# Will this change to a Trainium2 kernel pass its check?

The kernel runs 3 model parts in a row (qwen306, citri, f5) on the 8 cores of one Trainium2 chip. It is written with Tile and Bass and kept as a source tree under src/, which a build step joins into one file. The check builds it, runs it in the instruction-level simulator with the race detector on, and compares the outputs with a reference. The source before the change passes.

## The change

~~~diff
--- a/src/f5/attention.py
+++ b/src/f5/attention.py
@@ -28,19 +28,18 @@
         out.append(q)
     v = ctx.sb("f5_v", [P, TT, P], BF16, plan.V)
     nc.scalar.copy(v, vs)
-    turned = [rotated(ctx, i, q) for i, q in enumerate(out)]
-    warm.matmuls(ctx, 9, 7)
-    return (*turned, v)
-def rotated(ctx, i, q):
-    nc, kept = ctx.nc, ctx.kept
-    swapped = ctx.bank(f"f5_swap{i}", [P, T], F32, 2 + i)
-    nc.tensor.matmul(swapped, kept["perm"], q, start=True, stop=True)
-    a, b = (ctx.sb(f"f5_rope{x}{i}", [P, T], BF16, plan.TMP + 1024 * j) for j, x in enumerate("ab"))
-    nc.vector.tensor_tensor(a, q, kept["f5_cos"], ALU.mult)
-    nc.vector.tensor_tensor(b, swapped, kept["f5_sin"], ALU.mult)
-    r = ctx.sb(f"f5_r{i}", [P, T], BF16, plan.QR + 1024 * i)
+    return (*rotated(ctx, out), v)
+def rotated(ctx, qk):
+    nc, kept, shape = ctx.nc, ctx.kept, [P, 2, T]
+    swapped = ctx.bank("f5_swapped", shape, F32, 2)
+    a, b, r = (ctx.sb(f"f5_rope_{n}", shape, BF16, at) for n, at in (("a", plan.TMP), ("b", plan.TMP + 2048), ("r", plan.QR)))
+    for i, x in enumerate(qk):
+        nc.tensor.matmul(swapped[:, i, :], kept["perm"], x, start=True, stop=True)
+        nc.vector.tensor_tensor(a[:, i, :], x, kept["f5_cos"], ALU.mult)
+    warm.matmuls(ctx, 8, 7)
+    nc.vector.tensor_tensor(b, swapped, kept["f5_sin"].unsqueeze(1).to_broadcast(shape), ALU.mult)
     nc.vector.tensor_tensor(r, a, b, ALU.add)
-    return r
+    return r[:, 0, :], r[:, 1, :]
 class Attention:
     def __init__(self, ctx):
         self.ctx, (self.q, self.k, self.v) = ctx, project(ctx)
@@ -72,11 +71,9 @@
         rows = slice(HD * h, HD * h + HD)
         for j in range(TT if i == TT - 1 else 0):
             self.ctx.nc.tensor.matmul(self.mix_bank[rows, :], self.v[:, j, rows], self.pts[h][:, j, :], start=j == 0, stop=j == TT - 1)
-    def warm(self, n):
-        warm.matmuls(self.ctx, 1, 7)
     def run(self):
-        stages = [(2, self.normalize), (0, self.scores), (0, self.shift), (1, self.exponents), (2, self.turn)]
-        pipeline.run(2 * TT, stages + [(0, self.warm), (2, self.evacuate), (3, self.mix)])
+        stages = [(3, self.normalize), (0, self.scores), (1, self.shift), (2, self.exponents), (3, self.turn)]
+        pipeline.run(2 * TT, stages + [(4, self.evacuate), (5, self.mix)])
         send = self.ctx.sb("f5_mix_send", [P, T], BF16, plan.MIXS)
         self.ctx.nc.scalar.activation(send, self.mix_bank, ACT.Identity, bias=self.ctx.kept["qkv_bias"][:, 2:3])
         return send
--- a/src/f5/plan.py
+++ b/src/f5/plan.py
@@ -1,7 +1,7 @@
 from src.common.arena import WORK
 TRIG = WORK + 59648
 COS = TRIG + 3072
-WEFF = WORK + 15360
+WEFF = WORK + 17408
 N1 = WORK + 28 * 1024
 Y1T = N1 + 960
 LANDING = WORK
@@ -9,7 +9,7 @@
 QK = WORK + 8192
 QR = QK + 2048
 TMP = QR + 2048
-V = TMP + 2048
+V = TMP + 4096
 PROB = WORK + 44 * 1024
 PT = PROB + 3072
 MIXS = PT + 8192
~~~

## Review

The diff reshapes rotated, the stage offsets in Attention.run and the offsets in src/f5/plan.py. This look starts at the first hunk's file: what tiles, banks and per-iteration tile slots does src/f5/attention.py use around the changed lines?

~~~text
$ cat -n src/f5/attention.py | sed -n '1,80p'
1	from src.citri.config import OWN
2	from src.common import pipeline, softmax, turn, warm
3	from src.common.base import ACT, ALU, BF16, F32, P
4	from src.f5 import enter, plan
5	from src.f5.config import HD, KN, SCALE, T, TT
6	def project(ctx):
7	    nc, w, bias, full = ctx.nc, ctx.kept["w_eff"], ctx.kept["qkv_bias"], T // OWN
8	    edge = full * OWN
9	    qk = [ctx.bank(f"f5_qk{i}", [P, T], F32, i) for i in range(2)]
10	    vs = ctx.bank("f5_v_sum", [P, TT, P], F32, 4)
11	    def add(out, lhs, rhs, k, first):
12	        nc.tensor.matmul(out, lhs, rhs, start=k == 0 and first, stop=k == KN - 1, skip_group_check=True)
13	    for half, by_core in enumerate(ctx.kept["n_by_core"]):
14	        tiles = range(3 * half, 3 * half + 3)
15	        for i in range(2):
16	            for k in tiles:
17	                lhs = w[:, k, P * i : P * i + P]
18	                add(qk[i][:, :edge], lhs, by_core[:, :full, k % 3, :], k, True)
19	                add(qk[i][:, edge:], lhs, by_core[:, full, k % 3, : T - edge], k, False)
20	        n = enter.side_by_side(ctx, half)
21	        for i in range(TT):
22	            for k in tiles:
23	                add(vs[:, i, :], n[:, k % 3, P * i : P * i + P], w[:, k, 2 * P :], k, i == 0)
24	    out = []
25	    for i in range(2):
26	        q = ctx.sb(f"f5_q{i}", [P, T], BF16, plan.QK + 1024 * i)
27	        nc.scalar.activation(q, qk[i], ACT.Identity, bias=bias[:, i : i + 1], scale=1.0 if i else SCALE)
28	        out.append(q)
29	    v = ctx.sb("f5_v", [P, TT, P], BF16, plan.V)
30	    nc.scalar.copy(v, vs)
31	    turned = [rotated(ctx, i, q) for i, q in enumerate(out)]
32	    warm.matmuls(ctx, 9, 7)
33	    return (*turned, v)
34	def rotated(ctx, i, q):
35	    nc, kept = ctx.nc, ctx.kept
36	    swapped = ctx.bank(f"f5_swap{i}", [P, T], F32, 2 + i)
37	    nc.tensor.matmul(swapped, kept["perm"], q, start=True, stop=True)
38	    a, b = (ctx.sb(f"f5_rope{x}{i}", [P, T], BF16, plan.TMP + 1024 * j) for j, x in enumerate("ab"))
39	    nc.vector.tensor_tensor(a, q, kept["f5_cos"], ALU.mult)
40	    nc.vector.tensor_tensor(b, swapped, kept["f5_sin"], ALU.mult)
41	    r = ctx.sb(f"f5_r{i}", [P, T], BF16, plan.QR + 1024 * i)
42	    nc.vector.tensor_tensor(r, a, b, ALU.add)
43	    return r
44	class Attention:
45	    def __init__(self, ctx):
46	        self.ctx, (self.q, self.k, self.v) = ctx, project(ctx)
47	        self.mix_bank = ctx.bank("f5_mix", [P, T], F32, 6)
48	        self.small = ctx.sb("f5_att_small", [P, 2 * TT, 4], F32, plan.SMALL)
49	        self.pts = [ctx.sb(f"f5_pt{h}", [P, TT, T], BF16, plan.PT + 4096 * h) for h in range(2)]
50	        self.s, self.prob, self.turned = {}, {}, {}
51	    def scores(self, n):
52	        h, i = divmod(n, TT)
53	        rows = slice(HD * h, HD * h + HD)
54	        s = self.s[n] = self.ctx.bank(f"f5_s{n}", [P, T], F32, n % 4)
55	        self.ctx.nc.tensor.matmul(s, self.q[rows, P * i : P * i + P], self.k[rows, :], start=True, stop=True)
56	    def shift(self, n):
57	        softmax.shift(self.ctx, self.s[n], self.small[:, n])
58	    def exponents(self, n):
59	        self.prob[n] = self.ctx.sb(f"f5_p{n}", [P, T], BF16, plan.PROB + 1024 * (n % 3))
60	        softmax.exponents(self.ctx, self.prob[n], self.s.pop(n), self.small[:, n])
61	    def normalize(self, n):
62	        softmax.normalize(self.ctx, self.prob[n], self.small[:, n])
63	    def turn(self, n):
64	        prob = self.prob.pop(n)
65	        self.turned[n] = self.ctx.bank(f"f5_pturn{n}", [P, TT, P], BF16, 4 + n % 2)
66	        turn.blocks(self.ctx, self.turned[n], [prob[:, P * j : P * j + P] for j in range(TT)])
67	    def evacuate(self, n):
68	        h, i = divmod(n, TT)
69	        turn.evacuate(self.ctx, True, self.pts[h][:, :, P * i : P * i + P], self.turned.pop(n))
70	    def mix(self, n):
71	        h, i = divmod(n, TT)
72	        rows = slice(HD * h, HD * h + HD)
73	        for j in range(TT if i == TT - 1 else 0):
74	            self.ctx.nc.tensor.matmul(self.mix_bank[rows, :], self.v[:, j, rows], self.pts[h][:, j, :], start=j == 0, stop=j == TT - 1)
75	    def warm(self, n):
76	        warm.matmuls(self.ctx, 1, 7)
77	    def run(self):
78	        stages = [(2, self.normalize), (0, self.scores), (0, self.shift), (1, self.exponents), (2, self.turn)]
79	        pipeline.run(2 * TT, stages + [(0, self.warm), (2, self.evacuate), (3, self.mix)])
80	        send = self.ctx.sb("f5_mix_send", [P, T], BF16, plan.MIXS)
~~~

The file keeps score banks at n % 4, turned banks at 4 + n % 2, probability slots at n % 3, and swapped now spans [P, 2, T] from bank 2. The import at line 2 names src/common/pipeline.py. In which order does pipeline.run call stages with offsets 0 to 5, so which tile reuse precedes which reader?

~~~text
$ cat -n src/common/pipeline.py | sed -n '1,40p'
1	class Pipeline:
2	    def __init__(self, count, stages, fill=None):
3	        self.count, self.stages, self.fill, self.next = count, stages, fill or {}, 0
4	        self.steps = count + max(lag for lag, _ in stages)
5	    def step(self):
6	        if self.next < self.steps:
7	            for lag, stage in self.stages:
8	                if 0 <= self.next - lag < self.count:
9	                    stage(self.next - lag)
10	            for other in self.fill.get(self.next, ()):
11	                other()
12	            self.next += 1
13	    def run(self):
14	        while self.next < self.steps:
15	            self.step()
16	def run(count, stages, fill=None):
17	    Pipeline(count, stages, fill).run()
18	def spread(work, first, step=1, each=1):
19	    return {first + step * (i // each): work[i : i + each] for i in range(0, len(work), each)}
20	def merge(*fills):
21	    out = {}
22	    for fill in fills:
23	        for step, work in fill.items():
24	            out.setdefault(step, []).extend(work)
25	    return out
~~~

pipeline.run goes through the stage list in order at each step and calls a stage with step minus lag, so the new list puts exponents(n) at step n+2 and scores(n+4) at step n+4. The diff moves offsets in src/f5/plan.py. Which byte ranges do WEFF, V, TMP, N1, LANDING and PROB now take?

~~~text
$ cat -n src/f5/plan.py | sed -n '1,50p'
1	from src.common.arena import WORK
2	TRIG = WORK + 59648
3	COS = TRIG + 3072
4	WEFF = WORK + 15360
5	N1 = WORK + 28 * 1024
6	Y1T = N1 + 960
7	LANDING = WORK
8	Y1G = WORK
9	QK = WORK + 8192
10	QR = QK + 2048
11	TMP = QR + 2048
12	V = TMP + 2048
13	PROB = WORK + 44 * 1024
14	PT = PROB + 3072
15	MIXS = PT + 8192
16	SMALL = MIXS + 1024
17	XB = WORK + 25 * 1024
18	X1 = XB + 2048
19	XBF = X1 + 2048
20	C = XBF + 1024
21	SQ = C + 1024
22	H = SQ + 1024
23	UP = H + 1024
24	HID = UP + 1024
25	Y2 = HID + 2048
26	T1 = Y2 + 1024
27	NAT = T1 + 2048
28	RSTD = NAT + 2048
~~~

In the old plan WEFF starts at WORK + 15360, where V ends if f5_v takes 1024 bytes; the diff moves both up by 2048. Line 7 of attention.py takes w_eff. Which lines of src place tiles at plan.WEFF, N1, LANDING, TRIG or at other offsets under src/f5?

~~~text
$ grep -rnE 'plan\.|WORK \+|WORK\b' src/f5
src/f5/plan.py:1:from src.common.arena import WORK
src/f5/plan.py:2:TRIG = WORK + 59648
src/f5/plan.py:4:WEFF = WORK + 15360
src/f5/plan.py:5:N1 = WORK + 28 * 1024
src/f5/plan.py:7:LANDING = WORK
src/f5/plan.py:8:Y1G = WORK
src/f5/plan.py:9:QK = WORK + 8192
src/f5/plan.py:13:PROB = WORK + 44 * 1024
src/f5/plan.py:17:XB = WORK + 25 * 1024
src/f5/enter.py:15:        n = ctx.sb(f"f5_n{i}", [P, 3, OWN], BF16, plan.N1 + 480 * i)
src/f5/enter.py:21:    out = ctx.sb(f"n_all{i}", [P, 3, T], BF16, plan.Y1G + 3072 * i)
src/f5/enter.py:28:    y1 = ctx.sb("y1_by_position", [P, OWN, KN], BF16, plan.Y1T)
src/f5/attention.py:26:        q = ctx.sb(f"f5_q{i}", [P, T], BF16, plan.QK + 1024 * i)
src/f5/attention.py:29:    v = ctx.sb("f5_v", [P, TT, P], BF16, plan.V)
src/f5/attention.py:38:    a, b = (ctx.sb(f"f5_rope{x}{i}", [P, T], BF16, plan.TMP + 1024 * j) for j, x in enumerate("ab"))
src/f5/attention.py:41:    r = ctx.sb(f"f5_r{i}", [P, T], BF16, plan.QR + 1024 * i)
src/f5/attention.py:48:        self.small = ctx.sb("f5_att_small", [P, 2 * TT, 4], F32, plan.SMALL)
src/f5/attention.py:49:        self.pts = [ctx.sb(f"f5_pt{h}", [P, TT, T], BF16, plan.PT + 4096 * h) for h in range(2)]
src/f5/attention.py:59:        self.prob[n] = self.ctx.sb(f"f5_p{n}", [P, T], BF16, plan.PROB + 1024 * (n % 3))
src/f5/attention.py:80:        send = self.ctx.sb("f5_mix_send", [P, T], BF16, plan.MIXS)
src/f5/ffn.py:12:        self.hid = ctx.sb("f5_hid", [P, FT, OWN], BF16, plan.HID)
src/f5/ffn.py:23:        t = self.ctx.sb(f"f5_up_n{m}", [P, OWN], F32, plan.UP + 256 * (m % 4))
src/f5/ffn.py:37:        return gated(self.ctx, "f5_y2", self.out, self.ctx.kept["mod"][5], start, BF16, plan.Y2)
src/f5/ffn.py:41:    mine = ctx.sb("y2_rows", [OWN, KD, P], BF16, plan.NAT)
src/f5/ffn.py:43:    landing = ctx.sb("y2_landing", [P, 4, D], BF16, plan.LANDING)
src/f5/prepare.py:8:        raw = ctx.sb(f"f5_{name}_raw", [P, TT, half], BF16, plan.TRIG + 1536 * i)
src/f5/prepare.py:15:        wide = ctx.kept[f"f5_{name}_wide"] = ctx.sb(f"f5_{name}_wide", [P, TT, 2, half, 2], BF16, plan.TRIG + 1536 * i + 256)
src/f5/prepare.py:28:        out = ctx.kept[f"f5_{name}"] = ctx.sb(f"f5_{name}", [P, T], BF16, plan.COS + 1024 * i)
src/f5/prepare.py:39:    eff = ctx.sb("w_eff", [P, KN, 3 * P], BF16, plan.WEFF)
src/f5/oproj.py:14:    start = ctx.sb(f"{name}_start", [P, KD, OWN], F32, plan.XB)
src/f5/oproj.py:22:    t = ctx.sb(f"{name}_t", [P, KD, OWN], F32, plan.T1)
src/f5/oproj.py:39:    x1 = gated(ctx, "f5_x1", ps, mod[2], start, F32, plan.X1)
src/f5/oproj.py:40:    xb = ctx.sb("f5_x1_bf", [P, KD, OWN], BF16, plan.XBF)
src/f5/oproj.py:45:    m = ctx.sb("f5_m2", [P, OWN], F32, plan.RSTD)
src/f5/oproj.py:47:    c = ctx.sb("f5_c2", [P, KD, OWN], BF16, plan.C)
src/f5/oproj.py:49:    h = ctx.sb("f5_h2", [P, KD, OWN], BF16, plan.H)
src/f5/oproj.py:53:    sq = ctx.sb("f5_sq2", [P, KD, OWN], BF16, plan.SQ)
src/f5/oproj.py:57:    rstd = ctx.sb("f5_rstd2", [P, OWN], F32, plan.RSTD + 256)
~~~

The placements show w_eff at plan.WEFF in src/f5/prepare.py line 39 with shape [P, KN, 3 * P] in BF16, but not what lies above it in other stages. Who writes w_eff, when is it prepared, which tiles feed it, and in what shape are f5_cos and f5_sin held for the new broadcast?

~~~text
$ cat -n src/f5/prepare.py | sed -n '1,60p'
1	from src.common import turn
2	from src.common.base import ACT, ALU, BF16, F32, P
3	from src.f5 import plan
4	from src.f5.config import FT, HD, KD, KN, SCALE, T, TT
5	def load(ctx):
6	    nc, half = ctx.nc, HD // 2
7	    for i, name in enumerate(("cos", "sin")):
8	        raw = ctx.sb(f"f5_{name}_raw", [P, TT, half], BF16, plan.TRIG + 1536 * i)
9	        nc.sync.dma_start(out=raw, in_=ctx.ins[f"f5_{name}"][:, :].rearrange("(i p) d -> p i d", p=P))
10	        ctx.kept[f"f5_{name}_raw"] = raw
11	def widen(ctx):
12	    nc, half = ctx.nc, HD // 2
13	    for i, name in enumerate(("cos", "sin")):
14	        raw = ctx.kept[f"f5_{name}_raw"]
15	        wide = ctx.kept[f"f5_{name}_wide"] = ctx.sb(f"f5_{name}_wide", [P, TT, 2, half, 2], BF16, plan.TRIG + 1536 * i + 256)
16	        for h in range(2):
17	            for odd in range(2):
18	                nc.gpsimd.tensor_scalar(wide[:, :, h, :, odd], raw, -1.0 if i and not odd else 1.0, None, ALU.mult)
19	    perm = ctx.kept["perm"] = ctx.arena.const("perm", [P, P], BF16)
20	    pairs, ident = (x.rearrange("p (i o) -> p i o", o=2) for x in (perm, ctx.kept["ident"]))
21	    for odd in range(2):
22	        nc.gpsimd.tensor_copy(pairs[:, :, odd], ident[:, :, 1 - odd])
23	def tables(ctx):
24	    for i, name in enumerate(("cos", "sin")):
25	        wide = ctx.kept[f"f5_{name}_wide"]
26	        t = ctx.bank(f"f5_{name}_turned", [P, TT, P], BF16, 7)
27	        turn.blocks(ctx, t, [wide[:, j].rearrange("p h d o -> p (h d o)") for j in range(TT)])
28	        out = ctx.kept[f"f5_{name}"] = ctx.sb(f"f5_{name}", [P, T], BF16, plan.COS + 1024 * i)
29	        ctx.nc.vector.tensor_copy(out, t.rearrange("p j t -> p (j t)"))
30	def loads(ctx):
31	    parts = []
32	    for i, n in enumerate("qkv"):
33	        src = ctx.ins[f"f5_w_{n}"][:, :].rearrange("(k p) n -> p k n", p=P)
34	        parts.append((src, slice(P * i, P * i + P)))
35	    return [("f5qkv", [P, KD, 3 * P], parts)]
36	def weights(ctx):
37	    nc, mod, vec = ctx.nc, ctx.kept["mod"], ctx.kept["f5"]
38	    w = ctx.stream.take("f5qkv")
39	    eff = ctx.sb("w_eff", [P, KN, 3 * P], BF16, plan.WEFF)
40	    for k in range(KN):
41	        nc.scalar.activation(eff[:, k, :], w[:, k, :], ACT.Copy, scale=mod[1][:, k : k + 1])
42	    for k in range(KN, KD):
43	        far = eff[:, k - KN, :]
44	        nc.vector.scalar_tensor_tensor(far, w[:, k, :], mod[1][:, k : k + 1], far, ALU.mult, ALU.add)
45	    shift = ctx.arena.const("shift_bf", [P, KD], BF16)
46	    nc.vector.tensor_copy(shift, mod[0])
47	    ps = ctx.bank("qkv_bias", [P, 3], F32, 4)
48	    for i in range(3):
49	        for k in range(KD):
50	            nc.tensor.matmul(ps[:, i : i + 1], w[:, k, P * i : P * i + P], shift[:, k : k + 1], start=k == 0, stop=k == KD - 1)
51	    bias = ctx.arena.const("qkv_bias_sum", [P, 3], F32)
52	    for i, n in enumerate("qkv"):
53	        nc.vector.tensor_tensor(bias[:, i : i + 1], ps[:, i : i + 1], vec[f"b_{n}"], ALU.add)
54	    nc.vector.tensor_scalar(bias[:, :1], bias[:, :1], SCALE, None, ALU.mult)
55	    ctx.stream.done("f5qkv")
56	    ctx.kept.update(w_eff=eff, qkv_bias=bias)
57	def up_bias(ctx):
58	    nc, const, mod = ctx.nc, ctx.arena.const, ctx.kept["mod"]
59	    shift = const("up_shift_bf", [P, KD], BF16)
60	    nc.vector.tensor_copy(shift, mod[3])
~~~

prepare.weights writes w_eff from nc.scalar and nc.vector, ahead of the attention that reads it, so the moved range may lie over another stage's memory. Hazards: w_eff's new bytes, bank 3's second half, pipeline rotation, the PE warm count. Who calls prepare.weights and prepare.widen, and which files place tiles from WORK?

~~~text
$ grep -rnE 'prepare\.|\.weights\b|WORK\b.*=|= .*WORK|def bank|def sb\b|side_by_side|attention\.|Attention\(' src
src/citri/plan.py:2:C = WORK + 25 * 1024 - 896
src/citri/plan.py:18:DIAG = WORK
src/citri/plan.py:19:MISC = WORK + 54272
src/qwen/plan.py:6:XT = WORK
src/schedule.py:34:    ctx.stream.add(citri_ffn.loads(ctx, 1) + prepare.loads(ctx))
src/schedule.py:41:    heads, att = qkv.Qkv(ctx), attention.Attention(ctx)
src/schedule.py:55:    in_down = {0: build[28:40], 1: build[40:52], 2: [*build[52:], lambda: prepare.widen(ctx)], 4: [lambda: prepare.tables(ctx)]}
src/schedule.py:61:    prepare.load(ctx)
src/schedule.py:70:    prepare.weights(ctx)
src/schedule.py:71:    prepare.up_bias(ctx)
src/schedule.py:73:    heads = f5_attention.Attention(ctx)
src/common/base.py:11:    def sb(self, name, shape, dtype, at):
src/common/base.py:13:    def bank(self, name, shape, dtype, bank):
src/common/arena.py:10:WORK = CONST + CONST_BYTES
src/common/arena.py:31:    def sb(self, name, shape, dtype, at):
src/common/arena.py:39:    def bank(self, name, shape, dtype, bank):
src/f5/plan.py:2:TRIG = WORK + 59648
src/f5/plan.py:4:WEFF = WORK + 15360
src/f5/plan.py:5:N1 = WORK + 28 * 1024
src/f5/plan.py:7:LANDING = WORK
src/f5/plan.py:8:Y1G = WORK
src/f5/plan.py:9:QK = WORK + 8192
src/f5/plan.py:13:PROB = WORK + 44 * 1024
src/f5/plan.py:17:XB = WORK + 25 * 1024
src/f5/enter.py:19:def side_by_side(ctx, i):
src/f5/attention.py:20:        n = enter.side_by_side(ctx, half)
~~~

src/schedule.py calls prepare.weights at line 70 and f5_attention.Attention at line 73, and src/common/arena.py defines sb and bank at lines 31 and 39. What runs between and around those calls, so which tiles can be live over WORK + 17408 when w_eff is written?

~~~text
$ cat -n src/schedule.py | sed -n '36,95p'
36	    kept["vec"] = Columns(ctx, "qwen", ["qwen306_g_m"], vector_rows(0))
37	    ctx.stream.start(EARLY_SLOTS)
38	    load.gain_rows(ctx)
39	    consts.flags(ctx)
40	def qwen(ctx):
41	    heads, att = qkv.Qkv(ctx), attention.Attention(ctx)
42	    steps = att.steps({})
43	    tables = [lambda: load.tables(ctx, slice(0, 4)), lambda: load.tables(ctx, slice(4, 8))]
44	    heads.run(merge(spread(tables, 1, 2), spread([steps.step] * 4, 9)))
45	    qkv.load_own(ctx)
46	    ctx.stream.start(until="f5down0")
47	    small_loads(ctx)
48	    steps.run()
49	    qkv.keep_own(ctx)
50	    ctx.kept["vec"].turn(3)
51	    oproj.run(ctx, att.recv)
52	    vectors = [lambda: taps.vectors(ctx, 0), lambda: taps.vectors(ctx, 1), lambda: mod.vectors(ctx), lambda: mod.condition(ctx)]
53	    build = [lambda i=i, b=b: taps.matrix(ctx, b, i) for b in range(2) for i in range(30)]
54	    in_step = merge(spread(vectors, 6), spread(build[:28], 10, each=2))
55	    in_down = {0: build[28:40], 1: build[40:52], 2: [*build[52:], lambda: prepare.widen(ctx)], 4: [lambda: prepare.tables(ctx)]}
56	    mlp.Mlp(ctx).run(in_step, in_down)
57	def small_loads(ctx):
58	    for b in range(2):
59	        taps.load(ctx, b, vector_rows(1 + b))
60	    mod.load(ctx, vector_rows(3))
61	    prepare.load(ctx)
62	def citri(ctx):
63	    blocks.first(ctx, ctx.kept["y0T"][:, :6, 48:], lambda: mod.run(ctx), lambda: output.run(ctx))
64	    blocks.second(ctx, lambda: warm.matmuls(ctx, 5, 7))
65	def f5(ctx):
66	    kept = ctx.kept
67	    enter.run(ctx)
68	    ctx.stream.start(behind=ctx.broadcasts.waits["normed1"])
69	    mod.columns(ctx)
70	    prepare.weights(ctx)
71	    prepare.up_bias(ctx)
72	    warm.matmuls(ctx, 4, 7)
73	    heads = f5_attention.Attention(ctx)
74	    y1_output.run(ctx)
75	    enter.residual(ctx)
76	    send = heads.run()
77	    recv = ctx.broadcasts.scatter("f5_mix", send.rearrange("p (s t) -> p s t", s=8))
78	    ctx.broadcasts.close()
79	    x = kept["f5_x"].rearrange("p t k -> p k t")
80	    base = f5_oproj.gate_base(ctx, "f5_x1", kept["mod"][2], [x, x[:, :2]], kept["f5"]["b_o"])
81	    warm.matmuls(ctx, 8, 7)
82	    kept["to_first"].store()
83	    f5_ffn.output(ctx, f5_ffn.Ffn(ctx, *f5_oproj.run(ctx, recv, base)).run())
~~~

The same grep pointed to sb and bank in src/common/arena.py at lines 31 and 39, through which each tile here is placed. Does the arena release an overlapped tile and order its last reads before the new writer, and can bank() place a tile of 4096 bytes over two banks?

~~~text
$ cat -n src/common/arena.py | sed -n '1,60p'
1	from contextlib import ExitStack
2	from concourse import mybir
3	BANK = 2048
4	RING_SLOT, RING_SLOTS = 8192, 12
5	RING = 0
6	EARLY_SLOTS = 7
7	LATE = RING + EARLY_SLOTS * RING_SLOT
8	CONST = RING + RING_SLOT * RING_SLOTS
9	CONST_BYTES = 10240
10	WORK = CONST + CONST_BYTES
11	LIMIT = 192 * 1024
12	VECTOR_ROWS = LIMIT - 1024
13	RECEIVE = VECTOR_ROWS - 19136
14	def nbytes(shape, dtype):
15	    size = mybir.dt.size(dtype)
16	    for n in shape[1:]:
17	        size *= n
18	    return size
19	class Arena:
20	    def __init__(self, tc):
21	        self.tc, self.stack = tc, ExitStack()
22	        self.sbuf = self.stack.enter_context(tc.sbuf_pool(name="arena", bufs=1))
23	        self.psum = self.stack.enter_context(tc.psum_pool(name="banks", bufs=1))
24	        self.const_at = CONST
25	        self.count = 0
26	    def close(self):
27	        self.stack.close()
28	    def tag(self):
29	        self.count += 1
30	        return f"t{self.count}"
31	    def sb(self, name, shape, dtype, at):
32	        assert at % 32 == 0 and at + nbytes(shape, dtype) <= LIMIT, (name, at)
33	        return self.sbuf.tile(list(shape), dtype, name=name, tag=self.tag(), offset=at)
34	    def const(self, name, shape, dtype):
35	        at = self.const_at
36	        self.const_at += -(-nbytes(shape, dtype) // 32) * 32
37	        assert self.const_at <= CONST + CONST_BYTES, name
38	        return self.sb(name, shape, dtype, at)
39	    def bank(self, name, shape, dtype, bank):
40	        return self.psum.tile(list(shape), dtype, name=name, tag=self.tag(), offset=bank * BANK)
~~~

schedule.py runs prepare.weights after enter.run and before Attention; y1_output.run, after project, and citri, before, remain unread. arena.sb and bank pass offsets to pool.tile without checking neighbours, so those lines did not show release or bank crossing. Which offsets in src/citri/plan.py, named by the earlier grep, fall in WORK + 17408 to 22016?

~~~text
$ cat -n src/citri/plan.py | sed -n '1,50p'
1	from src.common.arena import WORK
2	C = WORK + 25 * 1024 - 896
3	CG = C + 1024
4	SQ = CG + 1024
5	RSTD = SQ + 1024
6	UP = RSTD + 704
7	HID = UP + 4 * 352
8	Y = HID + 2048
9	XB = Y + 2016
10	YB = XB + 2016
11	XBB = YB + 1024
12	CX = XBB + 1024
13	CY = CX + 960
14	U = CY + 960
15	X1 = U + 960
16	SMALL = X1 + 2016
17	NAT = SMALL + 512
18	DIAG = WORK
19	MISC = WORK + 54272
~~~

src/citri/plan.py lists no start in WORK + 17408 to 22016: C starts at 25 * 1024 - 896, DIAG at WORK with unread length. Open: DIAG's length, tiles by y1_output, the two-bank DVE read, the unsqueezed broadcast. Which bank allocations, DIAG uses and broadcast views does src show?

~~~text
$ grep -rnE '\.bank\(|unsqueeze|to_broadcast|plan\.DIAG|plan\.XT' src
src/citri/squeeze.py:12:    ps = ctx.bank(f"squeezed{b}", [1, SQ], F32, 7)
src/citri/squeeze.py:20:    total = ctx.bank(f"sq_total{b}", [SQ, 1], F32, 7)
src/citri/squeeze.py:23:    ex = ctx.bank(f"excited{b}", [P, KD], F32, 6)
src/citri/output.py:7:    t = ctx.bank("y1_turned", [OWN, KD, P], BF16, 2)
src/citri/conv.py:8:        u = ctx.bank(f"conv_{name}{half}", [P, 3, width], F32, bank)
src/citri/conv.py:22:    row = ctx.bank("conv_mean0", [1, width], F32, 6)
src/citri/conv.py:36:    gain = ctx.kept[f"citri{b}"]["g_a_bf"].unsqueeze(2).to_broadcast([P, KD, width])
src/citri/conv.py:42:    mean = ctx.bank(f"mean_{name}", [P, width], F32, 6)
src/citri/conv.py:48:    nc.vector.tensor_tensor(c, u, m.unsqueeze(1).to_broadcast([P, KD, width]), ALU.subtract)
src/citri/conv.py:55:    var = ctx.bank(f"ln_var_{name}", [P, width], F32, 6)
src/citri/taps.py:13:    nc.sync.dma_start(out=w_ex[SQ:, :], in_=ins[f"citri_b_ex{b}"][:].unsqueeze(0))
src/citri/taps.py:15:    nc.sync.dma_start(out=b_sq, in_=ins[f"citri_b_sq{b}"][:].unsqueeze(1))
src/citri/taps.py:33:        w["diag"] = ctx.sb(f"taps_diag{b}", [P, TAPS * KD, P], BF16, plan.DIAG + 7680 * b)
src/citri/taps.py:38:    ps = ctx.bank(f"c_bias{b}", [P, FT + 1], F32, 7)
src/citri/ffn.py:14:        self.out = [ctx.bank(f"c_down{b}_{half}", [P, 3, width], F32, 4 + half) for half in range(2)]
src/citri/ffn.py:17:        ps = self.banks[m] = self.ctx.bank(f"c_up{self.b}_{m}", [P, self.width], F32, m % 4)
src/qwen/output.py:8:        t = ctx.bank(f"y0_{name}_turned", [n, KD, P], BF16, 2 + b)
src/qwen/mlp.py:20:        ps = self.banks[n] = self.ctx.bank(f"gate_up{n}", [P, 2, OWN], F32, 4 + n % 4)
src/qwen/mlp.py:33:        nc.vector.tensor_tensor(xn, self.ctx.kept["xg"], rstd.unsqueeze(1).to_broadcast([P, KD, OWN]), ALU.mult)
src/qwen/mlp.py:40:            self.ctx.nc.vector.tensor_tensor(both, self.banks.pop(n), rstd.unsqueeze(1).to_broadcast([P, 2, OWN]), ALU.mult)
src/qwen/mlp.py:51:        ps = self.banks[i] = self.ctx.bank(f"down{i}", [P, len(tiles), OWN], F32, i % 4)
src/qwen/attention.py:22:        s = self.s[n] = self.ctx.bank(f"s{n}", [P, wide], F32, 2 * (n % 2))
src/qwen/attention.py:37:        self.turned[n] = self.ctx.bank(f"pturn{n}", [P, blocks, P], BF16, 4 + n % 2)
src/qwen/attention.py:51:                self.banks[g] = self.ctx.bank(f"mix{h}_{g}", [P, hi - lo], F32, 6 + g % 2)
src/qwen/load.py:48:            gain = gains[:, g, lo : lo + half].unsqueeze(1).unsqueeze(1).to_broadcast([P, n_tiles, n, half])
src/qwen/load.py:50:                x = raw[:, i, tiles].unsqueeze(2).to_broadcast([P, n_tiles, n, half])
src/qwen/qkv.py:9:        self.xT = ctx.sb("xT", [P, KD, T], BF16, plan.XT)
src/qwen/qkv.py:15:        t = self.banks["x", i] = self.ctx.bank(f"xturn{i}", [P, KD, P], BF16, i % 2)
src/qwen/qkv.py:29:        ps = self.banks["qkv", i] = self.ctx.bank(f"qkv{i}", [P, 4 * HD], F32, 2 + i % 2)
src/qwen/qkv.py:62:        factor = self.small[:, i, 8:11].unsqueeze(2).to_broadcast([P, 3, HD])
src/qwen/qkv.py:65:        t = self.banks["t", i] = self.ctx.bank(f"qkturn{i}", [P, 3, P], BF16, 4 + i % 2)
src/qwen/qkv.py:89:        t = ctx.bank(f"own_turned{b}", [P, KD, rows.shape[0]], BF16, 4 + b)
src/qwen/oproj.py:16:    banks = [ctx.bank(f"attn_out{b}", [P, len(g), OWN], F32, b) for b, g in enumerate(GROUPS)]
src/qwen/oproj.py:32:        nc.vector.tensor_tensor(xg[:, sl], x1[:, sl], gain[:, sl].unsqueeze(2).to_broadcast([P, len(tiles), OWN]), ALU.mult)
src/qwen/oproj.py:37:    total = ctx.bank("x1_total", [P, OWN], F32, 3)
src/common/warm.py:5:    out = ctx.bank(f"warm{ctx.kept['warmed']}", [P, 4, P], F32, bank)
src/common/warm.py:7:        ctx.nc.tensor.matmul(out, ident, ident.unsqueeze(1).to_broadcast([P, 4, P]), start=True, stop=True)
src/common/base.py:14:        return self.arena.bank(name, shape, dtype, bank)
src/common/vectors.py:22:        turned = self.ctx.bank(self.name + "_turned", [P, n], BF16, bank)
src/common/norms.py:10:    ctx.nc.gpsimd.tensor_tensor(out, in_, ctx.kept["minus_half"].to_broadcast(list(out.shape)), ALU.pow)
(61 lines in all)
~~~

taps_diag takes 7680 bytes at DIAG plus 7680 * b, so DIAG's two blocks end at WORK + 15360, and y1_turned is in bank 2. The unsqueezed broadcast has a like in src/qwen/mlp.py line 40. Where does to_first, stored late at schedule.py line 82, lie, who uses RECEIVE, and does qwen's wide score tile pass one bank under vector reads?

~~~text
$ grep -rnE 'to_first|RECEIVE|VECTOR_ROWS|\bwide\b.*=|nc\.[a-z]+\.(tensor_reduce|reduce_max|max)\(|^(T|D|KD|KN|HD|TT|OWN|T, .*|D, .*|KD, .*) =|\.sb\(.*(y0T|rows|recv|f5_x"|y1T|own)' src
src/citri/squeeze.py:10:        nc.vector.tensor_reduce(pool[:, sl], y[half][:, :, skip : skip + OWN], AX.X, ALU.add)
src/citri/config.py:1:T, D, FF, SQ, TAPS = 640, 768, 1536, 96, 5
src/citri/config.py:2:KD, FT = D // 128, FF // 128
src/citri/output.py:9:    mine = ctx.sb("y1_rows", [OWN, KD, P], BF16, plan.NAT)
src/citri/output.py:11:    ctx.kept["to_first"].send(ctx.outs[1], [T, D], [(0, OWN, mine.rearrange("t k d -> t (k d)"))])
src/qwen/config.py:1:T, D, HD, FF = 1024, 1024, 128, 3072
src/qwen/config.py:2:KD, TT, FT = D // 128, T // 128, FF // 256
src/qwen/config.py:8:OWN = FRONT + CITRI + 2 * HALO
src/qwen/output.py:13:    ctx.kept["to_first"].send(ctx.outs[0], [T, D], parts)
src/qwen/mlp.py:15:        recv = [ctx.sb(f"pair_recv{i}", [P, KD, OWN], BF16, PAIR + 2176 * i) for i in range(2)]
src/qwen/mlp.py:60:            kept["y0T"] = self.ctx.sb("y0T", [P, KD, OWN], BF16, plan.Y0)
src/qwen/attention.py:21:        wide = P * (i + 1)
src/qwen/attention.py:26:        nc.tensor.matmul(s[:, wide - P :], self.kept["ident"], self.kept["causal"], start=False, stop=True)
src/qwen/qkv.py:45:        nc.vector.tensor_reduce(self.small[:, i, 4:7], sq, AX.X, ALU.add)
src/qwen/qkv.py:81:            tile = ctx.sb(f"x_own{i}", [FRONT, KD * P] if i == 0 else [CITRI + 2 * HALO, KD * P], BF16, at)
src/schedule.py:27:    kept["to_first"] = exchange.ToFirst(ctx)
src/schedule.py:82:    kept["to_first"].store()
src/common/arena.py:12:VECTOR_ROWS = LIMIT - 1024
src/common/arena.py:13:RECEIVE = VECTOR_ROWS - 19136
src/common/vectors.py:1:from src.common.arena import VECTOR_ROWS
src/common/vectors.py:4:    return VECTOR_ROWS + 256 * i
src/common/vectors.py:17:        self.rows = ctx.sb(name + "_rows", [n, P], BF16, rows_at)
src/common/exchange.py:3:from src.common.arena import RECEIVE, nbytes
src/common/exchange.py:16:ROWS = RECEIVE + 14016
src/common/exchange.py:20:        self.ctx, self.stack, at = ctx, ExitStack(), RECEIVE
src/common/exchange.py:23:            self.recv[name] = ctx.sb(f"recv_{name}", shape, dtype, at)
src/common/softmax.py:3:    ctx.nc.vector.tensor_reduce(small[:, 0:1], scores, AX.X, ALU.max, negate=True)
src/f5/config.py:1:T, D, HD, FF = 512, 1024, 64, 2048
src/f5/config.py:2:KD, KN, TT, FT = D // 128, 6, T // 128, FF // 128
src/f5/config.py:3:OWN = T // 8
src/f5/enter.py:30:    to_owner = p2p.Exchange(ctx, "y1", ctx.sb("f5_x", [P, T // CORES, KN], BF16, ROWS), p2p.owners(OWN, T // CORES))
src/f5/ffn.py:41:    mine = ctx.sb("y2_rows", [OWN, KD, P], BF16, plan.NAT)
src/f5/ffn.py:44:    ctx.kept["to_first"].send_to_sbuf(ctx.outs[2][:, :], mine.rearrange("t k d -> t (k d)"), landing)
src/f5/ffn.py:45:    ctx.kept["to_first"].store()
src/f5/prepare.py:15:        wide = ctx.kept[f"f5_{name}_wide"] = ctx.sb(f"f5_{name}_wide", [P, TT, 2, half, 2], BF16, plan.TRIG + 1536 * i + 256)
src/f5/prepare.py:25:        wide = ctx.kept[f"f5_{name}_wide"]
~~~

f5_x lies at ROWS, RECEIVE plus 14016, y1_rows at citri NAT, and softmax.py line 3 reduces scores on nc.vector, with width P * (i + 1) in qwen, T 1024. The line for to_first's own memory was not shown. Where do the modulation columns read by prepare.weights, MISC tiles and y0T lie?

~~~text
$ grep -rnE 'plan\.MISC|^(Y0|XT|PAIR|ROWS) =|"mod"\] =|mod=|(const|sb)\(f?"[^"]*(mod|cond|shift|scale|col)|MISC \+|def (send|store|matmuls)|plan\.[A-Z0-9]+ \+ [0-9]{4,}' src
src/citri/squeeze.py:4:def send(ctx, b, y, skip):
src/citri/taps.py:8:    at = plan.MISC + 2688 * b
src/citri/taps.py:33:        w["diag"] = ctx.sb(f"taps_diag{b}", [P, TAPS * KD, P], BF16, plan.DIAG + 7680 * b)
src/qwen/mlp.py:17:    def matmuls(self, n):
src/qwen/mlp.py:30:    def send_normed(self):
src/qwen/mlp.py:56:    def store(self, i):
src/qwen/plan.py:6:XT = WORK
src/qwen/plan.py:29:Y0 = GATE + 4 * GATE_BUF
src/qwen/attention.py:14:        self.send = [ctx.sb(f"mix_send{h}", [P, 8, OWN], BF16, plan.MIXS + 2176 * h) for h in range(HEADS)]
src/qwen/attention.py:55:    def store(self, n):
src/qwen/load.py:5:    tile = ctx.sb(f"x_{i}", [P, KD * P], BF16, plan.XIN + 2048 * i)
src/qwen/load.py:21:    gains = ctx.sb("trig_gain", [P, 2, HD], BF16, plan.RAW + 2048)
src/qwen/load.py:29:    sin = ctx.sb("sin", [P, TT, 3, HD], BF16, plan.TABLES + 6144)
src/qwen/qkv.py:28:    def matmuls(self, i):
src/common/warm.py:2:def matmuls(ctx, count, bank):
src/common/p2p.py:9:    def send(self, send):
src/common/exchange.py:16:ROWS = RECEIVE + 14016
src/common/exchange.py:17:PAIR = ROWS + 768
src/common/exchange.py:58:    def send(self, out, shape, parts):
src/common/exchange.py:69:    def send_to_sbuf(self, out, tile, landing):
src/common/exchange.py:74:    def store(self):
src/f5/mod.py:32:    mine = const("mod_mine", [P, 6], F32)
src/f5/mod.py:37:    mod = ctx.kept["mod"] = [flat[:, 8 * j : 8 * j + 8] for j in range(6)]
src/f5/enter.py:21:    out = ctx.sb(f"n_all{i}", [P, 3, T], BF16, plan.Y1G + 3072 * i)
src/f5/attention.py:26:        q = ctx.sb(f"f5_q{i}", [P, T], BF16, plan.QK + 1024 * i)
src/f5/attention.py:38:    a, b = (ctx.sb(f"f5_rope{x}{i}", [P, T], BF16, plan.TMP + 1024 * j) for j, x in enumerate("ab"))
src/f5/attention.py:41:    r = ctx.sb(f"f5_r{i}", [P, T], BF16, plan.QR + 1024 * i)
src/f5/attention.py:49:        self.pts = [ctx.sb(f"f5_pt{h}", [P, TT, T], BF16, plan.PT + 4096 * h) for h in range(2)]
src/f5/attention.py:59:        self.prob[n] = self.ctx.sb(f"f5_p{n}", [P, T], BF16, plan.PROB + 1024 * (n % 3))
src/f5/prepare.py:8:        raw = ctx.sb(f"f5_{name}_raw", [P, TT, half], BF16, plan.TRIG + 1536 * i)
src/f5/prepare.py:15:        wide = ctx.kept[f"f5_{name}_wide"] = ctx.sb(f"f5_{name}_wide", [P, TT, 2, half, 2], BF16, plan.TRIG + 1536 * i + 256)
src/f5/prepare.py:28:        out = ctx.kept[f"f5_{name}"] = ctx.sb(f"f5_{name}", [P, T], BF16, plan.COS + 1024 * i)
src/f5/prepare.py:45:    shift = ctx.arena.const("shift_bf", [P, KD], BF16)
src/f5/prepare.py:59:    shift = const("up_shift_bf", [P, KD], BF16)
src/f5/oproj.py:12:    shift = ctx.arena.const(f"{name}_shift", [P, KD], F32)
~~~

taps tiles use MISC plus 2688 * b, DIAG plus 7680 * b, and y0T starts at GATE plus 4 * GATE_BUF; the placement of mod's flat tile was not shown. Open: that placement, to_first's source bytes, and the library's own rule on bank crossing, which was not read in lib/. Does the changed kernel pass the check?

## Verdict

1. The change merges both rotations into shared tiles, of which swapped spans two banks, moves V and w_eff up 2048 bytes, delays the attention stages other than scores and drops their warm matmuls.
2. SBUF: with T 512 (f5/config.py:1), a takes WORK+12288 to 14336, b to 16384, V starts at 16384 and takes 1024 bytes to 17408, where w_eff starts. Its 6*384*2 = 4608 bytes end at 22016, below XB and C (24704) and N1 (28672). DIAG ends at 15360. r takes 10240 to 12288.
3. PSUM: swapped is 2*512*4 = 4096 bytes, banks 2 and 3; each matmul fills one bank. The vector engine reads both at once; qwen/attention.py:21 and softmax.py:3 show a vector reduction over scores up to 1024 wide. The library rule was not read, so this is likely allowed.
4. Pipeline (pipeline.py:7-9): scores(n+4) comes at step n+4, after exponents(n) at n+2; exponents(n+3) at n+5, after turn(n) at n+3; turn(n+2) at n+5, after evacuate(n) at n+4; mix(3) at 8, after evacuate(3) at 7. No slot waits on a later release.
5. Broadcast of f5_sin: qwen/mlp.py:40 has the same form; values agree with the old ones.
6. Open: the flat modulation tile's place, to_first's source, and Tile's ordering of overlapping tiles, not read. The bank crossing weighs most; likely harmless.

Forecast: passes.

## The check

~~~text
tile_stack_qwen306_citri_f5.py: 40 modules, 1503 lines
Relative error of output 0 in the simulator: 3.406e-03
Relative error of output 1 in the simulator: 3.855e-03
Relative error of output 2 in the simulator: 4.764e-03
1 passed
~~~

## What the pass rests on

The kernel passed with the three errors printed. The safety likely rests most on V moving to TMP + 4096, since b now takes TMP + 2048 to TMP + 4096, where f5_v lay and is read until mix. How do docs describe a tile placed at an offset over another tile that is still to be read?

~~~text
$ grep -rnE 'offset=|overlap|deadlocked waiting for tile slot|released? when|release' docs
(library or docs, not printed)
~~~

The result pointed to docs/trainium-docs/programming-models/02-tile.md lines 48 to 61, on placement by hand: overlapping is permitted and the first write waits for the last use of tiles written earlier there. What do those lines say about a tile that is read again after another tile has been placed and written over its bytes?

~~~text
$ cat -n docs/trainium-docs/programming-models/02-tile.md | sed -n '44,80p'
(library or docs, not printed)
~~~

Line 48 of 02-tile.md says that, where tiles are placed with offset=, a tile's first write is held back until every tile written earlier on its bytes has been used for the last time. In attention.py v is written before rotated and read in mix. With V back at TMP + 2048, does b's first write wait for a mix that itself depends on b?

V at TMP + 4096 keeps f5_v clear of f5_rope_b, which takes TMP + 2048 to TMP + 4096. With V at TMP + 2048, v's 1024 bytes lie inside b. nc.scalar.copy writes v before rotated, and mix reads v last, so b's first write must wait for mix. Mix needs the turned probabilities, these need scores, scores read r, and r is the sum of a and b. That is a cycle which Tile's scheduler should refuse at the build.

~~~diff
--- a/src/f5/plan.py
+++ b/src/f5/plan.py
@@ -9,7 +9,7 @@
 QK = WORK + 8192
 QR = QK + 2048
 TMP = QR + 2048
-V = TMP + 4096
+V = TMP + 2048
 PROB = WORK + 44 * 1024
 PT = PROB + 3072
 MIXS = PT + 8192
~~~

Deadlock at the build: Tile's scheduler stops on a tile slot, likely with f5_rope_b waiting for the release of f5_v, and the 8 cores never run.

~~~text
tile_stack_qwen306_citri_f5.py: 40 modules, 1503 lines
E   concourse.bass_interp.DeadlockException: Deadlock detected!
E   Tile f5_rope_b_7612 (needed by I-7627, InstTensorTensor from src/f5/attention.py:40) is waiting for a slot of tag 't485' of pool 'arena' (bufs=1); live tiles on the bytes of that tag's free slots: f5_v_7608.
E   Tile y1_turned_7633 (needed by I-7634, InstMatmult from src/common/turn.py:5) is waiting for a slot of tag 't492' of pool 'banks' (bufs=1); live tiles on the bytes of that tag's free slots: f5_swapped_7610.
E   If tiles on the same bytes must be live at the same time, give one of them other bytes, for example with offset= or a larger ring window.
Core 0 deadlocked waiting for tile slot f5_rope_b_7612 (space=SB, bytes=262144, tag=Some("t485_arena_95")) in I-7627
Core 0 deadlocked waiting for tile slot y1_turned_7633 (space=PSUM, bytes=262144, tag=Some("t492_banks_98")) in I-7634
(cores stuck: [0]; every core's waits and its program are in check.log)
1 failed
~~~

## Why

In src/f5/plan.py, V moves from TMP + 2048 to TMP + 4096, where f5_rope_b ends. In src/f5/attention.py, f5_v is written before rotated is called and last read in mix, which depends on f5_rope_b through r, the scores and the probabilities. With only V put back, Tile's scheduler stopped at the build: f5_rope_b was waiting for a slot whose bytes the live f5_v held. The changed kernel passed; the runs do not isolate the move of w_eff, the two-bank f5_swapped or the new stage lags. In the source before the change and in the version that passed, f5_v lay past the end of the rope tiles; with f5_v on bytes of f5_rope_b, which is written after f5_v and needed before f5_v's last read, the build deadlocked.

Read before the verdict: src/f5/attention.py:1-80, src/common/pipeline.py:1-40, src/f5/plan.py:1-50, src/f5/prepare.py:1-60, src/schedule.py:36-95, src/common/arena.py:1-60, src/citri/plan.py:1-50.
